# Will this change to a Trainium2 kernel pass its check?

The kernel runs 4 model parts in a row (falcon, t5enc, olmo, t5dec) on the 8 cores of one Trainium2 chip. It is written with Tile and Bass and kept as a source tree under src/, which a build step joins into one file. The check builds it, runs it in the instruction-level simulator with the race detector on, and compares the outputs with a reference. The source before the change passes.

## The change

~~~diff
--- a/src/common/stream.py
+++ b/src/common/stream.py
@@ -28,10 +28,10 @@
         if after is not None:
             behind(self.tc, section, after, "leave the DMA engines to what comes first")
         return section
-    def load_parts(self, loads):
+    def load_parts(self, loads, queue=None):
         for one in loads:
             out, src = one.ends()
-            last = self.nc.sync.dma_start(out=out, in_=src)
+            last = (queue or self.nc.sync).dma_start(out=out, in_=src)
         return last
     def aside(self, loads, queue):
         return self._section(loads, queue, self.side, self.SIDE, None)
--- a/src/falcon/ln1.py
+++ b/src/falcon/ln1.py
@@ -3,7 +3,7 @@
 from src.common.exchange import BY_SENDER
 from src.common.norms import moments, root, shifted
 from src.common.pe import transposes
-from src.common.planner import Later, act_us, load_us, mm_us
+from src.common.planner import Later, act_us, mm_us
 from src.common.stream import Load
 from src.falcon.config import EPS
 from src.falcon.start import column
@@ -68,27 +68,21 @@
         self.k, self.x, self.loaded, self.share = k, {}, {}, {}
         self.h0 = k.tile("h0", [P, 2, KD, P], key="h")
         k.x_done, k.x_read = {}, []
-    def load_local(self, b, parts, prio):
-        k = self.k
+    def load_local(self, b, parts, lags):
+        k, queue = self.k, self.k.nc.scalar
         x = self.x[b] = k.tile(f"x{b}", [P, D], key="x", plus=b * 4 * KB)
         ops = []
-        for i in range(parts):
+        for i, lag in enumerate(lags):
             c = slice(i * D // parts, (i + 1) * D // parts)
             one = Load(x, k.ins["x"][b * P : (b + 1) * P, c], x[:, c])
-            ops.append(k.load(f"x{b}.{i}", 0.5 / parts, [one], prio=prio, parts=parts > 1))
+            emit = lambda one=one: k.stream.load_parts([one], queue) if parts > 1 else k.stream.aside([one], queue)
+            ops.append(k.op(f"x{b}.{i}", {"act": (0.4, emit)}, prio=b - 2, lag=lag))
         self.loaded[b] = [ops[i * parts // 4] for i in range(4)]
-    def share_load(self, tag, plus, first, per, engine):
+    def load_share(self, tag, plus, first, per, prio):
         k = self.k
         x = self.x[tag] = k.tile(f"x{tag}", [P, D], key="x_late", plus=plus)
-        return Load(x, lambda: k.ins["x"][bass.ds((k.prog.pid(engine) // per + first) * P, P), :])
-    def load_shares(self):
-        k, nc = self.k, self.k.nc
-        early = self.share_load("q", 0, 2, 4, nc.scalar)
-        emit = lambda: k.stream.aside([early], nc.scalar)
-        self.loaded["q"] = [k.op("xq", {"act": (0.5, emit)}, [k.ready_pid_act], -0.5, lag=8.5)] * 4
-        k.op("xq.share", {"sp": (load_us(0.5), lambda: None)}, prio=0.3)
-        late = self.share_load("h", 4 * KB, 4, 2, nc.sync)
-        self.loaded["h"] = [k.load("xh", 0.5, [late], prio=0.5)] * 4
+        one = Load(x, lambda: k.ins["x"][bass.ds((k.prog.pid(k.nc.sync) // per + first) * P, P), :])
+        self.loaded[tag] = [k.load("x" + tag, 0.5, [one], [k.ready_pid_sp], prio=prio)] * 4
     def normalize(self, b, ways, after=None):
         xn, normed = plan_ln1_block(self.k, b, self.x[b], self.loaded[b], b, after=after)
         self.k.x_done[b] = normed
--- a/src/falcon/qkv.py
+++ b/src/falcon/qkv.py
@@ -82,10 +82,11 @@
 def plan_ln1_qkv(k):
     k.k_done, k.q_done, k.v_done = {}, {}, {}
     ln = Ln1(k)
-    ln.load_local(0, 2, 0.1)
-    ln.load_local(1, 1, 0.14)
+    ln.load_local(0, 2, (2.3, 2.5))
+    ln.load_local(1, 1, (5.4,))
+    ln.load_share("q", 0, 2, 4, 0.1)
     plan_loads_qkv(k)
-    ln.load_shares()
+    ln.load_share("h", 4 * KB, 4, 2, 0.5)
     def project(b, at):
         cols, src = slice(b * P, (b + 1) * P), lambda d: ln.h0[:, b, d, :]
         k.k_done[b] = plan_kq(k, b, "w_k", src, cols, at, 20 + b)
--- a/src/falcon/start.py
+++ b/src/falcon/start.py
@@ -2,7 +2,7 @@
 from concourse import bass
 from src.common.config import ACTF, ALU, BF16, D, F32, KD, MASKED, P
 from src.common.constants import fill_below
-from src.common.pe import accumulate, keep_warm
+from src.common.pe import keep_warm
 from src.common.planner import Later, mm_us
 from src.common.stream import Load, on_all, one_row
 from src.falcon.config import HC, T
@@ -16,23 +16,24 @@
     )
     k.ready_zeros = op("zeros", {"dve": (0.2, lambda: const.make("zeros"))}, prio=-2)
     k.ready_ident = op("ident", {"pool": (0.7, lambda: const.make("ident", "minus_half"))}, prio=0)
-    k.ready_pid_act = op("pid_act", {"act": (2.3, lambda: k.prog.pid(nc.scalar))}, prio=-1)
-    op("warm_up", {"pe": (4.8, lambda: warm_up(50))}, [k.ready_zeros], prio=-1)
+    k.ready_pid_sp = op("pid_sp", {"sp": (2.3, lambda: k.prog.pid(nc.sync))}, prio=-1)
+    op("warm_up", {"pe": (4.0, lambda: warm_up(40))}, [k.ready_zeros], prio=-1)
     pid = op("pid_dve", {"dve": (2.0, lambda: k.prog.pid(nc.vector))}, prio=-1)
     k.vec, k.ready_vec = {}, {}
-    raw = k.tile("ga_ba_row", [1, 2, D], key="w_o")
+    raw, one = k.tile("ga_ba_row", [1, 2, D], key="w_o"), k.tile("one", [1, P])
     ab = k.tile("ga_ba", [P, 2, KD], F32)
-    columns = Later(lambda: k.tagged("pv", (P, 2 * KD), name="ga_ba_t"))
+    columns = Later(lambda: k.tagged("pv", (P, 2 * KD + P), name="ga_ba_t"))
     def turn():
         for n in range(2 * KD):
             row = raw[:, n // KD, n % KD :: KD]
-            out = columns.opened()[:, n : n + 1]
-            accumulate(nc, out, [(row, const.ident[0:1, 0:1])], start=n == 0, stop=n == 2 * KD - 1)
+            nc.tensor.matmul(columns.opened()[:, n : n + P], row, one[:], start=True, stop=True)
     def copy():
-        nc.vector.tensor_copy(ab[:].rearrange("p a n -> p (a n)"), columns[:])
+        nc.vector.tensor_copy(ab[:].rearrange("p a n -> p (a n)"), columns[:, 0 : 2 * KD])
+    ones = op("one", {"dve": (0.1, lambda: nc.vector.memset(one[:], 1.0))}, prio=-2)
     loads = [Load(raw, one_row(k.ins[name][:]), raw[:, i, :]) for i, name in enumerate(("g_a", "b_a"))]
-    loaded = k.load("ga_ba", 0.02, loads, prio=0.12)
-    t = op("turn_ga_ba", {"pe": (2.2, turn)}, [loaded, k.ready_ident], -0.5, opens="pv")
+    emit = lambda: k.stream.aside(loads, nc.scalar)
+    loaded = op("ga_ba_row", {"act": (0.6, emit)}, prio=-1.8, lag=2.6)
+    t = op("turn_ga_ba", {"pe": (2.8, turn)}, [loaded, ones], -0.5, opens="pv")
     c = op("ga_ba", {"dve": (0.1, copy)}, [t], 0.1, closes=[t])
     _put_vectors(k, ab, ("g_a", "b_a"), KD, c)
     for tag, n in (("q", 4), ("h", 8)):
~~~

## Review

The change moves the loads of x0 and x1 to the scalar queue and that of xq to sync, replaces the process id read on scalar by one on sync, and rewrites the turn of g_a and b_a into columns with 128-column matmuls. Which tiles, keys and waits does src/falcon/start.py set up around these lines?

~~~text
$ cat -n src/falcon/start.py | sed -n '1,80p'
1	import numpy as np
2	from concourse import bass
3	from src.common.config import ACTF, ALU, BF16, D, F32, KD, MASKED, P
4	from src.common.constants import fill_below
5	from src.common.pe import accumulate, keep_warm
6	from src.common.planner import Later, mm_us
7	from src.common.stream import Load, on_all, one_row
8	from src.falcon.config import HC, T
9	def plan_constants(k):
10	    nc, op, const = k.nc, k.op, k.const
11	    def warm_up(count):
12	        ps = k.tagged("st", (P, 2, 512), name="warm_up")
13	        keep_warm(nc, count, ps[:, 0, 0:P], const.zeros, P)
14	    k.keep_warm_op = lambda name, count, after, prio: op(
15	        name, {"pe": (mm_us(P, count), lambda: warm_up(count))}, [k.ready_zeros, *after], prio
16	    )
17	    k.ready_zeros = op("zeros", {"dve": (0.2, lambda: const.make("zeros"))}, prio=-2)
18	    k.ready_ident = op("ident", {"pool": (0.7, lambda: const.make("ident", "minus_half"))}, prio=0)
19	    k.ready_pid_act = op("pid_act", {"act": (2.3, lambda: k.prog.pid(nc.scalar))}, prio=-1)
20	    op("warm_up", {"pe": (4.8, lambda: warm_up(50))}, [k.ready_zeros], prio=-1)
21	    pid = op("pid_dve", {"dve": (2.0, lambda: k.prog.pid(nc.vector))}, prio=-1)
22	    k.vec, k.ready_vec = {}, {}
23	    raw = k.tile("ga_ba_row", [1, 2, D], key="w_o")
24	    ab = k.tile("ga_ba", [P, 2, KD], F32)
25	    columns = Later(lambda: k.tagged("pv", (P, 2 * KD), name="ga_ba_t"))
26	    def turn():
27	        for n in range(2 * KD):
28	            row = raw[:, n // KD, n % KD :: KD]
29	            out = columns.opened()[:, n : n + 1]
30	            accumulate(nc, out, [(row, const.ident[0:1, 0:1])], start=n == 0, stop=n == 2 * KD - 1)
31	    def copy():
32	        nc.vector.tensor_copy(ab[:].rearrange("p a n -> p (a n)"), columns[:])
33	    loads = [Load(raw, one_row(k.ins[name][:]), raw[:, i, :]) for i, name in enumerate(("g_a", "b_a"))]
34	    loaded = k.load("ga_ba", 0.02, loads, prio=0.12)
35	    t = op("turn_ga_ba", {"pe": (2.2, turn)}, [loaded, k.ready_ident], -0.5, opens="pv")
36	    c = op("ga_ba", {"dve": (0.1, copy)}, [t], 0.1, closes=[t])
37	    _put_vectors(k, ab, ("g_a", "b_a"), KD, c)
38	    for tag, n in (("q", 4), ("h", 8)):
39	        own = k.tile("ga_ba_" + tag, [P, 2, n], F32)
40	        def pick(n=n, own=own):
41	            first = (k.prog.pid(nc.vector) % (KD // n)) * n
42	            nc.vector.tensor_copy(own[:], ab[:, :, bass.ds(first, n)])
43	        own_ready = op("pick_" + tag, {"dve": (0.15, pick)}, [c, pid], prio=0.9)
44	        _put_vectors(k, own, ("g_a" + tag, "b_a" + tag), n, own_ready)
45	def column(k, name, i):
46	    tile, at = k.vec[name]
47	    return tile[:, at + i : at + i + 1]
48	def _put_vectors(k, tile, names, width, ready):
49	    for i, name in enumerate(names):
50	        k.vec[name] = (tile[:].rearrange("p a b -> p (a b)"), i * width)
51	        k.ready_vec[name] = ready
52	def plan_vectors(k, names, load_prio, prio, load_after, turn_after, bank="s1"):
53	    nc = k.nc
54	    count = [k.ins[n].shape[0] // P for n in names]
55	    raw = k.tile("rows_" + names[0], [sum(count), P])
56	    out = k.tile("cols_" + names[0], [P, sum(count)], F32)
57	    at, loads = 0, []
58	    for name, n in zip(names, count):
59	        def emit(name=name, n=n, at=at):
60	            k.stream.soft(raw[at : at + n, :], k.ins[name][:].rearrange("(n p) -> n p", p=P))
61	        loads.append(k.op(name, {"pool": (1.0, emit)}, [load_after], load_prio, lag=3.0))
62	        k.vec[name] = (out, at)
63	        at += n
64	    turned = Later(lambda: k.tagged(bank, (P, sum(count)), BF16, name="cols_t"))
65	    def turn():
66	        nc.tensor.transpose(turned.open()[:], raw[:], k.const.ident[: sum(count), : sum(count)])
67	    t = k.op("turn_" + names[0], {"pe": (0.2, turn)}, [*loads, k.ready_ident, turn_after], prio, opens=bank)
68	    copy = lambda: nc.vector.tensor_copy(out[:], turned[:])
69	    c = k.op("cols_" + names[0], {"dve": (0.2, copy)}, [t], prio, closes=[t])
70	    for name in names:
71	        k.ready_vec[name] = c
72	def plan_zero_scores(k):
73	    nc, op = k.nc, k.op
74	    k.ka = k.tile("ka", [P, 2, 2, T])
75	    k.qa = k.tile("qa", [P, 2, 2, T])
76	    def zero_ka(n):
77	        return lambda: nc.gpsimd.memset(k.ka[:, n // 4, n // 2 % 2, n % 2 * T // 2 : (n % 2 + 1) * T // 2], 0.0)
78	    def zero_qa(pair):
79	        dst = k.qa[:, pair, :, :].rearrange("p e (a b) -> p (e a) b", b=P)
80	        src = lambda: k.const.ident[:].unsqueeze(1).broadcast_to((P, 2 * T // P, P))
~~~

start.py printed the row tile raw on key w_o, columns on PSUM tag pv and the turn waiting for ready_ident. Which rings, semaphores or sections do the methods load_parts, aside and _section in src/common/stream.py use, and what does one scalar-queue side section assume about order?

~~~text
$ cat -n src/common/stream.py | sed -n '1,80p'
1	from src.common.config import P
2	from src.common.order import behind, see
3	class Load:
4	    def __init__(self, tile, src, out=None):
5	        self.tile, self.src, self.out = tile, src, tile[:] if out is None else out
6	    def ends(self):
7	        return self.out, self.src() if callable(self.src) else self.src
8	def by_rows(matrix):
9	    return matrix.rearrange("(p k) c -> p k c", p=P)
10	def by_blocks(matrix):
11	    return matrix.rearrange("(k p) c -> p k c", p=P)
12	def one_row(vector):
13	    return vector.rearrange("(o c) -> o c", o=1)
14	def on_all(vector):
15	    return vector.unsqueeze(0).broadcast_to((P, *vector.shape))
16	SMALL = 1024
17	class Stream:
18	    RING, SIDE = 16, 4
19	    def __init__(self, tc):
20	        self.tc, self.nc = tc, tc.nc
21	        sems = lambda name, count: [tc.alloc_semaphore(f"{name}{n}") for n in range(count)]
22	        self.ring, self.side = sems("ring", self.RING), sems("side", self.SIDE)
23	        self.turn = {id(self.ring): 0, id(self.side): 0}
24	    def load(self, loads, *, depth=RING, desc=None, gate=(), after=None):
25	        if gate:
26	            see(self.nc.sync, gate)
27	        section = self._section(loads, self.nc.sync, self.ring, depth, desc)
28	        if after is not None:
29	            behind(self.tc, section, after, "leave the DMA engines to what comes first")
30	        return section
31	    def load_parts(self, loads):
32	        for one in loads:
33	            out, src = one.ends()
34	            last = self.nc.sync.dma_start(out=out, in_=src)
35	        return last
36	    def aside(self, loads, queue):
37	        return self._section(loads, queue, self.side, self.SIDE, None)
38	    def soft(self, out, in_):
39	        return self.nc.gpsimd.dma_start(out=out, in_=in_)
40	    def _section(self, loads, queue, ring, depth, desc):
41	        first = self.turn[id(ring)]
42	        self.turn[id(ring)] = (first + len(loads)) % depth
43	        turns = [(ring[(first + n) % depth], one) for n, one in enumerate(loads)]
44	        ends = [one.ends() for one in loads]
45	        count, done = {}, {}
46	        for sem, one in turns:
47	            count[sem.name] = count.get(sem.name, 0) + 16
48	            done[sem, count[sem.name]] = [one.tile]
49	        count.clear()
50	        with self.tc.tile_critical(done=done, name="stream"):
51	            section = self.tc.active_crit_inst
52	            for n, ((sem, _), (out, src)) in enumerate(zip(turns, ends)):
53	                if count.get(sem.name):
54	                    queue.wait_ge(sem, count[sem.name])
55	                how = {} if desc is None else dict(max_dma_last_dim=desc)
56	                queue.dma_start(out=out, in_=src, **how).then_inc(sem, 16)
57	                count[sem.name] = count.get(sem.name, 0) + 16
58	        return section
~~~

start.py showed the process id operation pid_act on the scalar engine, which the change removes in favour of pid_sp on sync. Which lines of src/ use ready_pid_act, the prog.pid call, load_local, load_shares, load_parts, share_load or aside, so that a missed user would show?

~~~text
$ grep -rnE 'ready_pid|\.pid\(|load_local|load_share|load_parts|share_load|aside\(|def pid' src
src/common/stream.py:31:    def load_parts(self, loads):
src/common/stream.py:36:    def aside(self, loads, queue):
src/common/program.py:17:    def pid(self, engine):
src/common/planner.py:120:        emit = lambda: (self.stream.load_parts if parts else self.stream.load)(loads)
src/t5dec/stages.py:57:    own_columns(st.nc.gpsimd, st.tile("xs", [P, CW])[:], st.x, st.prog.pid(st.nc.gpsimd))
src/falcon/start.py:19:    k.ready_pid_act = op("pid_act", {"act": (2.3, lambda: k.prog.pid(nc.scalar))}, prio=-1)
src/falcon/start.py:21:    pid = op("pid_dve", {"dve": (2.0, lambda: k.prog.pid(nc.vector))}, prio=-1)
src/falcon/start.py:41:            first = (k.prog.pid(nc.vector) % (KD // n)) * n
src/falcon/mlp.py:15:        row = xor_index(k.prog.pid(k.nc.sync) % 4, i) * DC
src/falcon/mlp.py:20:        column = xor_index(k.prog.pid(k.nc.sync) % 4, i) * DC
src/falcon/qkv.py:85:    ln.load_local(0, 2, 0.1)
src/falcon/qkv.py:86:    ln.load_local(1, 1, 0.14)
src/falcon/qkv.py:88:    ln.load_shares()
src/falcon/ln1.py:30:            src = src[:, :, bass.ds((k.prog.pid(nc.vector) % (KD // chunks)) * chunks, chunks)]
src/falcon/ln1.py:71:    def load_local(self, b, parts, prio):
src/falcon/ln1.py:80:    def share_load(self, tag, plus, first, per, engine):
src/falcon/ln1.py:83:        return Load(x, lambda: k.ins["x"][bass.ds((k.prog.pid(engine) // per + first) * P, P), :])
src/falcon/ln1.py:84:    def load_shares(self):
src/falcon/ln1.py:86:        early = self.share_load("q", 0, 2, 4, nc.scalar)
src/falcon/ln1.py:87:        emit = lambda: k.stream.aside([early], nc.scalar)
src/falcon/ln1.py:88:        self.loaded["q"] = [k.op("xq", {"act": (0.5, emit)}, [k.ready_pid_act], -0.5, lag=8.5)] * 4
src/falcon/ln1.py:90:        late = self.share_load("h", 4 * KB, 4, 2, nc.sync)
src/falcon/oproj.py:13:    place = lambda: (k.prog.pid(nc.sync) // 4, k.prog.pid(nc.sync) % 4)
src/t5enc/stages.py:45:        own_columns(e.nc.gpsimd, e.xs[:, i, :], e.x[i], e.prog.pid(e.nc.gpsimd))
~~~

stream.py showed that load and aside both count from zero inside a critical section with 4 side and 16 ring semaphores, while load_parts leaves the wait to Tile; the grep showed no further user of ready_pid_act. start.py showed raw on key w_o and a PSUM tile on tag pv. Where in src/ are the keys w_o, x, x_late and h and the tag pv given their places and sizes?

~~~text
$ grep -rnE '"w_o"|"x_late"|"pv"|w_o=|x_late=|key="x"|key="h"|def tagged|def tile\(|"one"' src
src/common/arena.py:42:    def tile(self, plan, name, shape, dtype=BF16, key=None, plus=0, bufs=1):
src/common/program.py:38:    def tile(self, name, shape, dtype=BF16, **how):
src/common/planner.py:105:    def tagged(self, tag, shape, dtype=F32, name=None):
src/t5dec/config.py:17:        "w_q": cols, "w_k": cols, "w_v": cols, "w_o": cols, "w_cq": cols, "w_ck": cols, "w_cv": cols, "w_co": cols,
src/olmo/config.py:16:        "w_q": cols, "w_k": cols, "w_v": cols, "g_qn": (ALL8,), "g_kn": (ALL8,), "w_o": cols, "g_a2": (ALL8,),
src/olmo/plan.py:44:    one = s.filled("wo", [P, KD, CW], s.ins["w_o"].rearrange("(h e) n -> e h n", e=E))
src/falcon/stages.py:18:    k.h_mid = k.tile("h_mid", [P, 8, KD // 4 * P], key="h", plus=8 * KB)
src/falcon/down.py:21:            bank = "pv" if lo < 2 * P else "acc"
src/falcon/config.py:16:        "w_o": (None, DIE), "b_o": (DIE,),
src/falcon/start.py:23:    raw = k.tile("ga_ba_row", [1, 2, D], key="w_o")
src/falcon/start.py:25:    columns = Later(lambda: k.tagged("pv", (P, 2 * KD), name="ga_ba_t"))
src/falcon/start.py:35:    t = op("turn_ga_ba", {"pe": (2.2, turn)}, [loaded, k.ready_ident], -0.5, opens="pv")
src/falcon/plan.py:5:    x_late=0,
src/falcon/plan.py:7:    w_o=32, mix_in=48,
src/falcon/attention.py:16:    small = Later(lambda: k.tagged("pv", (P, 512), F32, name="small"))
src/falcon/attention.py:67:    b = _op(k, j, "turn_max", {"pe": (mm_us(P, 2), turn_max)}, [a], 0.1, opens="pv")
src/falcon/qkv.py:97:    plan_vectors(k, ("b_k", "b_q", "b_v"), 0.5, 0.9, k.ready_ident, at[KD - 1], bank="pv")
src/falcon/qkv.py:99:    at = ln.normalize(1, (("pv", "dve"), ("pv", "act")))
src/falcon/ln1.py:19:    key, plus = {0: ("xn", 0), 1: ("xn", 4 * KB), "q": ("x_late", 12 * KB), "h": ("x_late", 14 * KB)}[tag]
src/falcon/ln1.py:69:        self.h0 = k.tile("h0", [P, 2, KD, P], key="h")
src/falcon/ln1.py:73:        x = self.x[b] = k.tile(f"x{b}", [P, D], key="x", plus=b * 4 * KB)
src/falcon/ln1.py:82:        x = self.x[tag] = k.tile(f"x{tag}", [P, D], key="x_late", plus=plus)
src/falcon/ln1.py:99:        own = k.tile("own_" + tag, [P, n, P], key="x_late", plus={"q": 8, "h": 10}[tag] * KB)
src/falcon/oproj.py:17:        return by_blocks(k.ins["w_o"][bass.ds((gi * 4 + xor_index(c, i & 3)) * FC, FC), :])
src/falcon/oproj.py:18:    loads = k.filled_parts("w_o", 8, [P, 2, DC], lambda i: lambda: w_o_rows(i), "w_o")
src/falcon/oproj.py:21:    b_o = k.filled("b_o", [P, DC], on_all(k.ins["b_o"][:]), key="x", plus=4 * KB)
src/falcon/oproj.py:28:        xs = k.filled(f"xs{s}", [P, DC], columns, key="x", plus=s * KB)
src/t5enc/config.py:19:        "w_q": cols, "w_k": cols, "w_v": cols, "pos_bias": (ALL8, None), "w_o": cols, "g_m": (ALL8,),
src/t5enc/plan.py:12:    w_o=76, qt=84, kt=87,
src/t5enc/plan.py:64:    rows = ins["w_o"][:, :].rearrange("(r p j) n -> p r j n", p=P, j=2)
src/t5enc/plan.py:65:    loads = [e.filled("w_o", [P, KD, CW], rows, lambda t: t[:].rearrange("p (r j) n -> p r j n", j=2))]
~~~

plan.py holds the key table. Which offsets and sizes in KB do keys w_o, x, x_late and h get, and how many PSUM banks has tag pv?

~~~text
$ cat -n src/falcon/plan.py | sed -n '1,60p'
1	from src.common.arena import X_AT, Plan
2	from src.common.config import KB
3	SBUF = dict(
4	    w_up0=0, w_up1=16,
5	    x_late=0,
6	    h_in=16,
7	    w_o=32, mix_in=48,
8	    h2=64,
9	    x2=80,
10	    mix_src=88,
11	    x=92, xn=100, h=108, w_qkv=124, v=148, ka=153, qa=161, pt=169, mix=181, junk=182,
12	    w_up2=92, w_up3=108,
13	    w_down1=124, w_down2=140, recv=156, part=168, rest=181,
14	)
15	BANKS = dict(acc=(0, 1), s0=(2,), s1=(3,), st=(4,), pv=(6, 7))
16	def plan():
17	    fixed = {name: at * KB for name, at in SBUF.items()}
18	    return Plan({**fixed, "rows": X_AT["t5enc"]}, [(189 * KB, 204 * KB)])
~~~

The diff adds an unkeyed tile named one of 128 BF16 values; arena.py line 42 defines how tiles are placed. Where does a tile without a key go, and how large is that region?

~~~text
$ cat -n src/common/arena.py | sed -n '1,80p'
1	from concourse import mybir
2	from src.common.config import BF16, F32, KB, P
3	SBUF_BYTES = 212_480
4	BANK, BANKS = 2048, 8
5	CONST_AT = 209_792
6	X_AT = {"t5enc": 32 * KB, "olmo": 140 * KB, "olmo own": 31 * KB, "t5dec": 128 * KB}
7	def size_of(shape, dtype):
8	    size = mybir.dt.size(dtype)
9	    for n in shape[1:]:
10	        size *= n
11	    return -(-size // 32) * 32
12	class Plan:
13	    def __init__(self, fixed, small, banks=()):
14	        self.fixed, self.free, self.placed = fixed, [list(stretch) for stretch in small], {}
15	        self.banks = dict(banks)
16	        self.asked = set()
17	    def check(self):
18	        entries = {*self.fixed, *(("bank", name) for name in self.banks)}
19	        assert self.asked >= entries, entries - self.asked
20	    def leave(self, n):
21	        self.free[n][0] = self.free[n][1]
22	    def place(self, key, size):
23	        self.asked.add(key)
24	        if key in self.fixed:
25	            return self.fixed[key]
26	        if key not in self.placed:
27	            stretch = next((s for s in self.free if s[0] + size <= s[1]), None)
28	            assert stretch, f"no {size} bytes left for {key}: {self.free}"
29	            self.placed[key] = stretch[0]
30	            stretch[0] += size
31	        return self.placed[key]
32	class Banks:
33	    def __init__(self, arena, order):
34	        self.arena, self.order, self.turn = arena, list(order), 0
35	    def next(self, shape, dtype=F32, name="turn"):
36	        index = self.order[self.turn % len(self.order)]
37	        self.turn += 1
38	        return self.arena.bank(f"{name}_b{index}", index, shape, dtype)
39	class Arena:
40	    def __init__(self, sbuf, psum):
41	        self.sbuf, self.psum = sbuf, psum
42	    def tile(self, plan, name, shape, dtype=BF16, key=None, plus=0, bufs=1):
43	        size = size_of(shape, dtype)
44	        at = plan.place(key or name, size * bufs) + plus
45	        assert shape[0] <= P and at + size * bufs <= SBUF_BYTES, (name, at, size)
46	        return self.sbuf.tile(list(shape), dtype, name=name, offset=at, bufs=bufs)
47	    def bank(self, name, index, shape, dtype=F32):
48	        assert index * BANK + size_of(shape, dtype) <= BANKS * BANK, (name, index)
49	        return self.psum.tile(list(shape), dtype, name=name, offset=BANK * index)
~~~

Key offsets are fixed in plan.py, and tiles whose key, or name where no key is given, is not listed there share 189 to 204 KB. Open hazards are ring semaphore reuse, space for one, PSUM start flags and queue blocking. The old turn sent start only with n equal to 0 and stop only with the last column, the new one both on each matmul. What do the pages say on start, stop and pending zero regions of a PSUM bank?

~~~text
$ grep -rnE 'pending.?zero|zero.?region|start=True|start_flag|accumulat(e|ion) (flag|group)' docs
(library or docs, not printed)
~~~

The PSUM page lines 105 to 173 say that a start clears status bits of the bank on the 32-partition quadrants that the matmul writes, and no data outside the matmul's own output, so columns written earlier stay there; that hazard narrows to overlap, which later columns overwrite. stream.py showed aside counting from zero with no clear of its own. Where do the pages in docs/ describe done= and reuse of its semaphores by a later section?

~~~text
$ grep -rnE 'done=|\bdone\b.{0,40}semaphore|tile_critical.{0,80}(queue|clear|reset|order|wait)' docs
(library or docs, not printed)
~~~

The change frees the sync clock of x0, x1 and the rows. oproj.py lines 18 to 28 place w_o, b_o and xs over raw, x1 and x0. Which dependencies hold those loads behind the readers?

~~~text
$ cat -n src/falcon/oproj.py | sed -n '8,66p'
8	from src.falcon.config import DC, FC, NS
9	from src.falcon.ln1 import plan_rstd
10	from src.falcon.start import column
11	def plan_loads_o(k):
12	    nc, k.x2, k.x2_ready, k.o_done = k.nc, [], [], {}
13	    place = lambda: (k.prog.pid(nc.sync) // 4, k.prog.pid(nc.sync) % 4)
14	    def w_o_rows(i):
15	        g, c = place()
16	        gi = g * -1 + 1 if i & 4 else g
17	        return by_blocks(k.ins["w_o"][bass.ds((gi * 4 + xor_index(c, i & 3)) * FC, FC), :])
18	    loads = k.filled_parts("w_o", 8, [P, 2, DC], lambda i: lambda: w_o_rows(i), "w_o")
19	    k.w_o = [one.tile for one in loads]
20	    k.ready_w_o = [k.load(f"w_o{i}", 0.25, [one], prio=1.2, pace=k.k_done[4]) for i, one in enumerate(loads)]
21	    b_o = k.filled("b_o", [P, DC], on_all(k.ins["b_o"][:]), key="x", plus=4 * KB)
22	    b_down = k.filled("b_down", [P, DC], on_all(k.ins["b_down"][:]))
23	    bias, k.b_down = k.load("biases", 0.25, [b_o, b_down], [k.x_done[1]], prio=1.1), b_down.tile
24	    for s in range(NS):
25	        def columns(s=s):
26	            g, c = place()
27	            return k.ins["x"][bass.ds((g + 2 * s) * P, P), bass.ds(c * DC, DC)]
28	        xs = k.filled(f"xs{s}", [P, DC], columns, key="x", plus=s * KB)
29	        x2 = k.tile(f"x2_{s}", [P, DC], F32, key="x2", plus=s * 2 * KB)
30	        def add(xs=xs.tile, x2=x2):
31	            nc.vector.tensor_tensor(x2[:], xs[:], b_o.tile[:], ALU.add)
32	        loaded = k.load(f"xs{s}", 0.13, [xs], [k.x_done[0]], prio=1.1)
33	        k.x2_ready.append(k.op(f"x2_{s}", {"dve": (0.6, add)}, [loaded, bias, k.k_done[2]], 9))
34	        k.x2.append(x2)
35	def plan_o_proj(k, s, arrived):
36	    nc, tag = k.nc, f"o{s}"
37	    where = "acc" if s < NS - 1 else "s0"
38	    acc, steps = Later(lambda: k.tagged(where, (P, DC), name="o")), []
39	    for i in range(8):
40	        def pe(i=i):
41	            pairs = ((k.mix_in[s][:, i, f, :], k.w_o[i][:, f, :]) for f in range(2))
42	            accumulate(nc, acc.opened()[:], pairs, start=i == 0, stop=i == 7)
43	        steps.append((i, mm_us(DC, 2), pe, [arrived, k.ready_w_o[i]]))
44	    first, prev = k.chain(tag, tag, where, steps, 27 if s == 0 else 30 + s)
45	    k.o_done[s] = prev
46	    add = lambda: nc.vector.tensor_tensor(k.x2[s][:], acc[:], k.x2[s][:], ALU.add)
47	    stats = lambda: nc.vector.bn_stats(k.st2[s][:, 0, :], k.x2[s][:])
48	    a = k.op(f"{tag}.add", {"dve": (0.7, k.scoped(tag, add))}, [prev, k.x2_ready[s]], 8, closes=[first])
49	    b = k.op(f"{tag}.stats", {"dve": (0.6, k.scoped(tag, stats))}, [a], 8)
50	    part, lag = (lambda i: k.st2[s][:, i, :]), (8.0, 12.0, 13.0, 11.0)[s]
51	    return _to_die(k, f"st{s}", k.st2[s], part, NEAR_ENGINES, "late", [b], lag)
52	def _to_die(k, name, tile, part, engines, group, deps, lag):
53	    return k.exchange(name, to_die(name, engines, part), group, [tile[:]], deps, 7, lag)
54	def plan_ln2(k, s, arrived):
55	    nc, tag = k.nc, f"ln2_{s}"
56	    mv = k.tile("ln2_mv", [P, 2], F32, bufs=2)
57	    aggr = k.scoped(tag, lambda: moments(nc, mv[:], k.st2[s][:]))
58	    ag = k.op(f"{tag}.aggr", {"dve": (0.27, aggr)}, [arrived], 7)
59	    rs, ready = plan_rstd(k, f"{tag}_rs", mv, ag, 7)
60	    xn = k.tile("ln2_xn", [P, DC], bufs=2)
61	    def norm():
62	        nc.vector.tensor_scalar(xn[:], k.x2[s][:], mv[:, 0:1], rs[:], ALU.subtract, ALU.mult)
63	    n = k.op(f"{tag}.norm", {"dve": (0.4, k.scoped(tag, norm))}, [ready], 7)
64	    tp = Later(lambda: k.tagged("s1", (P, 4, P), BF16, name="ln2_t"))
65	    def turn():
66	        t = tp.open()
~~~

The grep in docs pointed to 02-tile.md lines 118 to 160 for sections with done. What do they say on sharing a semaphore between sections, on a tile under several keys and on engines that wait at entry?

~~~text
$ cat -n docs/trainium-docs/programming-models/02-tile.md | sed -n '116,170p'
(library or docs, not printed)
~~~

oproj.py gives the w_o loads the pace k_done[4], the biases the dependency x_done[1] and xs the dependency x_done[0]; 02-tile.md says that the count of a semaphore listed in done= carries over to later sections until the context closes, and that an increment waits for the count of the section before. Does src/common/pe.py pass the operands of matmul as the new turn does?

~~~text
$ cat -n src/common/pe.py | sed -n '1,50p'
1	from src.common.config import KD, P
2	def accumulate(nc, out, pairs, start=True, stop=True, then=None, **how):
3	    pairs = list(pairs)
4	    for n, (lhsT, rhs) in enumerate(pairs):
5	        last = nc.tensor.matmul(
6	            out, lhsT=lhsT, rhs=rhs, start=start and n == 0, stop=stop and n == len(pairs) - 1, **how
7	        )
8	        if then:
9	            then(last)
10	    return last
11	def project_T(nc, out, weight, x, ms=range(2), ks=range(KD), **how):
12	    for m in ms:
13	        last = accumulate(nc, out(m), ((weight(k, m), x(k)) for k in ks), **how)
14	    return last
15	def keep_warm(nc, n, ps, zeros, width=512, **how):
16	    how = {"start": True, "stop": True, **how}
17	    for _ in range(n):
18	        nc.tensor.matmul(ps, zeros[:, 0:P], zeros[:, 0:width], **how)
19	def transposes(nc, pairs, ident):
20	    for out, in_ in pairs:
21	        nc.tensor.transpose(out, in_, ident)
22	def turns(nc, pairs, ident, start=True, stop=True):
23	    for n, (out, in_) in enumerate(pairs):
24	        nc.tensor.matmul(out, in_, ident, start=start and n == 0, stop=stop, skip_group_check=True)
25	def slots(x):
26	    return x.rearrange("t (d k) -> t k d", k=KD)
27	def turn_slots(nc, views, x, ident):
28	    for n, view in enumerate(views):
29	        transposes(nc, ((view[:, i, :], slots(x)[:, 8 * n + i, :]) for i in range(8)), ident)
30	def split_copy(nc, out, ps, first):
31	    if first:
32	        nc.vector.tensor_copy(out=out[:, 0:first, :], in_=ps[:, 0:first, :])
33	    if first < out.shape[1]:
34	        nc.scalar.copy(out[:, first:, :], ps[:, first:, :])
35	def column_to_all(nc, ps, terms, ident, **how):
36	    return accumulate(nc, ps, ((term.broadcast_to([term.shape[0], P]), ident) for term in terms), **how)
37	def row_to_all(nc, ps, row, ones):
38	    return accumulate(nc, ps, [(ones[0:1, :], row)])
39	def row_to_columns(nc, ps, rows, ones):
40	    n = rows.shape[1]
41	    for k in range(n):
42	        accumulate(nc, ps[:, k : k + 1], [(rows[:, k, :], ones[0:1, 0:1])], start=k == 0, stop=k == n - 1)
~~~

The diff's pv tile is P by 2 KD plus P in F32, and the tile one is P BF16 values wide. Which values have P, D, KD, KB, NS, NB, HC, DC, DH, FC and KF in src/?

~~~text
$ grep -rnE '^\s*(P|D|KD|KB|NS|NB|HC|DC|DH|FC|KF|T|P, |D, |KB, |NS, |NB, |T, |HC, )[A-Za-z, ]*=|reuse_waits|main|Falcon\(' src
src/common/config.py:4:KB = 1024
src/common/config.py:5:P = 128
src/common/config.py:8:D = 2048
src/common/config.py:9:KD = D // P
src/common/config.py:13:DIE = ("core_b", "hbm")
src/common/exchange.py:9:TOKENS = dict(rearrange="R (S t) c -> S (t R) c")
src/t5dec/config.py:2:T = 128
src/t5dec/config.py:8:KF = FF // P
src/build.py:4:The walk starts at src/main.py. In the joined file each module's top-level names get the module's path as a prefix, so two
src/build.py:47:        self.prefix = "" if name == "src.main" else name.removeprefix("src.").replace(".", "_") + "__"
src/build.py:168:def main():
src/build.py:169:    load("src.main")
src/build.py:189:    for name in ["src.main", *LOADED]:
src/build.py:205:if __name__ == "__main__":
src/build.py:206:    main()
src/olmo/config.py:2:T = 256
src/olmo/config.py:8:TOK = P // N_CORES
src/falcon/stages.py:12:class Falcon(Planned):
src/falcon/config.py:2:T, FF = 1024, 8192
src/falcon/config.py:3:DH = 64
src/falcon/config.py:4:NB = T // P
src/falcon/config.py:5:NS = 4
src/falcon/config.py:6:HC = 4
src/falcon/config.py:7:FC = HC * DH
src/falcon/config.py:8:DC = D // 4
src/falcon/config.py:10:KF = FFC // P
src/t5enc/config.py:2:T, FF = 768, 5120
src/t5enc/config.py:5:FC = FF // N_CORES
src/t5enc/config.py:8:NB = 2 * T - 1
src/t5enc/plan.py:21:PB = SN + N_SN * T * 4
src/t5enc/plan.py:22:PT = PB + N_PB * T * 2
~~~

The full list of tiles in the small region was not printed. Scalar completion waits outside sections and PE order over st stay weighed as open. Does the changed kernel pass?

## Verdict

1. The change starts x0, x1 and the g_a, b_a rows on scalar, xq on sync, and turns the rows by 128-column matmuls. The src/ grep shows ready_pid_act used only in ln1.py line 88, which goes.
2. Columns: each matmul writes columns n to n+127 with start and stop. PSUM pages say start clears bits, not data, so column n keeps the value of matmul n. The tile is 32+128 F32, 640 bytes of a 2048-byte bank. pe.py line 18 passes the operands by position, as the new turn does (line 6 names lhsT and rhs), and the factor is 1.0.
3. The turn waits for the rows and for ones. A tile under two keys is finished when both are reached (02-tile.md line 147).
4. Side semaphores: two for the rows, one for x1, four available, so none repeats. Ring turns shift, but the counts of semaphores listed in done= continue until the context closes, and an increment waits for the count of the section before (line 157).
5. Overwrites: the xs loads are given the dependency x_done[0], the biases x_done[1], and the w_o loads the pace k_done[4] (oproj.py lines 20 to 32).
6. Open, weighed low: Tile's own waits for x0 on the scalar queue, warm-up use of bank st without a slot (start.py line 12), and space for the 256 bytes of one in the region of 15360 bytes, whose full list was not printed. The likely result is a pass.

Forecast: passes.

## The check

~~~text
tile_stack_falcon_t5_olmo_t5dec.py: 50 modules, 3266 lines
Relative error of output 0 in the simulator: 4.741e-03
Relative error of output 1 in the simulator: 6.352e-03
Relative error of output 2 in the simulator: 7.200e-03
Relative error of output 3 in the simulator: 8.164e-03
1 passed
~~~

## What the pass rests on

The check passed with relative errors from 4.741e-03 to 8.164e-03, so the answer is yes, the changed kernel passes. Of the hazards, one is the order inside the turn: its matmuls overlap in columns n to n+127, and the last one to write a column decides which value stays. Does the kernel fail when only that order is turned round?

The ascending order of n in turn() of src/falcon/start.py guards the gains and offsets of LN1. Each matmul fills 128 columns from n on with copies of one 128-value slice of raw, so the slice in column n stays right just because later matmuls begin further right. In descending order the matmul for n equal to 0 comes last and covers columns 0 to 127, so all 32 columns that copy() reads hold the slice of g_a that belongs to n equal to 0. Waits, banks and sizes stay the same, so likely nothing but the numbers fails.

~~~diff
--- a/src/falcon/start.py
+++ b/src/falcon/start.py
@@ -24,7 +24,7 @@
     ab = k.tile("ga_ba", [P, 2, KD], F32)
     columns = Later(lambda: k.tagged("pv", (P, 2 * KD + P), name="ga_ba_t"))
     def turn():
-        for n in range(2 * KD):
+        for n in reversed(range(2 * KD)):
             row = raw[:, n // KD, n % KD :: KD]
             nc.tensor.matmul(columns.opened()[:, n : n + P], row, one[:], start=True, stop=True)
     def copy():
~~~

Wrong values: the build and the simulator finish without a race or deadlock, and the comparison with the reference fails, likely on output 0 at least, since b_a is replaced by g_a values.

~~~text
tile_stack_falcon_t5_olmo_t5dec.py: 50 modules, 3266 lines
Relative error of output 0 in the simulator: 1.526e+00
Relative error of output 1 in the simulator: 1.691e+00
Relative error of output 2 in the simulator: 1.555e+00
Relative error of output 3 in the simulator: 1.542e+00
E   AssertionError: relative error 1.525890e+00 > 2e-2 in output 0
E   assert 1.525889626043019 < 0.02
1 failed
~~~

## Why

In `turn()` of `src/falcon/start.py`, the matmul for n fills columns n to n+127 of the PSUM tile `ga_ba_t`, so the matmuls overlap. With n ascending, each later matmul begins one column further right, so columns 0 to 31, which `copy()` reads, each keep their own slice of `raw`. The changed kernel passed with relative errors from 4.741e-03 to 8.164e-03. With `reversed()` as the sole edit, output 0 had a relative error of 1.526 and the comparison failed. The runs do not isolate the moves of loads between the queues or the side semaphores.

In these sources, the comparison passed where the last matmul to write each column that `copy()` reads carried that column's own slice, and failed where the matmul for n = 0 wrote last over all 32.

Read before the verdict: src/falcon/start.py:1-80, src/common/stream.py:1-80, src/falcon/plan.py:1-60, src/common/arena.py:1-80, src/falcon/oproj.py:8-66, docs/trainium-docs/programming-models/02-tile.md:116-170, src/common/pe.py:1-50.
